# Will this change to a Trainium2 kernel pass its check?

The kernel runs 3 model parts in a row (nemotron, olmoe, olmo) on the 8 cores of one Trainium2 chip. It is written with Tile and Bass and kept as a source tree under src/, which a build step joins into one file. The check builds it, runs it in the instruction-level simulator with the race detector on, and compares the outputs with a reference. The source before the change passes.

## The change

~~~diff
--- a/src/nemotron/prenorm.py
+++ b/src/nemotron/prenorm.py
@@ -38,8 +38,8 @@
 def sums_low(p):
     nc, x, stat, scratch = p.nc, p.arena["n_x1"], p.arena["n_stat1"], p.arena["n_scr"]
     nc.scalar.activation(scratch[:], x[:], ACT.Copy, accum_out=stat[:, 0:1])
-    nc.gpsimd.tensor_scalar(stat[:, 60:61], stat[:, 0:1], 1.0 / c.D, None, ALU.mult)
-    nc.gpsimd.tensor_scalar(stat[:, 1:2], stat[:, 0:1], -1.0 / c.D, None, ALU.mult)
+    nc.vector.tensor_scalar(stat[:, 60:61], stat[:, 0:1], 1.0 / c.D, None, ALU.mult)
+    nc.vector.tensor_scalar(stat[:, 1:2], stat[:, 0:1], -1.0 / c.D, None, ALU.mult)
     nc.scalar.activation(scratch[:], x[:], ACT.Square, bias=stat[:, 1:2], accum_out=stat[:, 2:3])
     norms.rsqrt(p, stat[:, 61:62], stat[:, 2:3], 1.0 / c.D, c.EPS)
 def normalize_low(p):
--- a/src/schedule.py
+++ b/src/schedule.py
@@ -89,56 +89,66 @@
     n_attention.mix(p, NA, 0, (5, 6))
     n_attention.send(p, NA)
     n_qkv.rotate(p, NB, (0, 1))
-    for i in (1, 2):
-        n_attention.scores(p, i, (2, 3, 4))
-        n_attention.weights(p, i)
     n_prenorm.own_slice(p, (0, 1))
     p.gains.build(p, 7)
     n_prenorm.gains_behind(p)
-    n_out.run(p, NA, (2, 3, 7))
-    for i in (1, 2):
-        n_attention.mix(p, NB, i, (4, 5, 6))
+    n_attention.scores(p, 1, (2, 3))
+    n_attention.weights(p, 1)
+    warm.run(p, 6, 7)
+    n_out.run(p, NA, (0, 1, 7))
+    n_attention.scores(p, 2, (4, 5, 6))
+    n_attention.mix(p, NB, 1, (2, 3, 4))
+    n_attention.weights(p, 2)
+    n_attention.mix(p, NB, 2, (5, 6, 4))
     n_attention.send(p, NB)
-    e_prenorm.constants(p, (0, 1))
-    constants.run(p, 0)
-    warm.run(p, 10, 7)
+    warm.run(p, 8, 7)
     ps = n_ffn.up_fast(p, NA, 0)
     n_ffn.statistics(p, NA, 1)
     n_ffn.hidden(p, NA, ps, 0, 9, 0)
     n_out.run(p, NB, (4, 5, 6))
     p.stream.done("n_wo")
-    n_prenorm_unshift(p)
-    warm.run(p, 10, 7)
-    run_some(up := n_ffn.up_slow(p, NB, (4, 5, 6)), 1)
+    n_ffn.down_fast(p, NA, (1, 2, 3))
+    for lane in (NA, NB):
+        n_handover.unshift(p, lane)
+    e_prenorm.constants(p, (7, 0))
+    constants.run(p, 7)
+    up = n_ffn.up_slow(p, NB, (4, 5, 6))
+    run_some(up, 1)
     n_ffn.statistics(p, NB, 7)
+    run_some(up, 1)
+    n_handover.run(p, NA, 0)
     run_all(up)
     n_ffn.release(p, "up")
-    n_ffn.down_fast(p, NA, (1, 2, 3))
+def olmoe(p):
     down = n_ffn.down_slow(p, NB, (4, 5, 6))
-    run_some(down, 3)
-    n_handover.run(p, NA, 0)
-    p.filler.add(down)
-def n_prenorm_unshift(p):
-    for lane in (NA, NB):
-        n_handover.unshift(p, lane)
-def olmoe(p):
-    p.filler.run(4)
+    run_some(down, 2)
     e_prenorm.own_slice(p, EA)
     e_prenorm.run(p, EA)
     qk, v = e_qkv.multiply(p, EA, (0, 1))
     e_prenorm.statistics(p, EA, 2)
     e_qkv.send_sums(p, EA, qk, 3)
-    p.filler.finish()
-    n_ffn.release(p, "down")
-    n_ffn.send(p, NB)
     e_qkv.rotate(p, EA, v, 7)
+    run_some(down, 2)
     e_attention.norm(p, EA, 2)
     e_attention.scores(p, EA, (0,))
     e_attention.weights(p, EA)
+    run_some(down, 1)
     e_attention.mix(p, EA, (1, 3))
+    run_all(down)
+    n_ffn.release(p, "down")
+    n_ffn.send(p, NB)
+    e_out.run(p, EA, (0, 2))
+    p.filler.add(n_handover.output(p, NA, (5, 6)))
+    p.filler.run(4)
+    warm.run(p, 6, 7)
+    both = experts.up(p, EA, 0, (0, 1))
+    experts.statistics(p, EA, 2)
+    p.nc.scalar.preload_act_table(ACT.Silu)
+    experts.hidden(p, EA, 0, both)
     n_handover.run(p, NB, 4)
-    warm.run(p, 6, 7)
-    e_out.run(p, EA, (0, 2))
+    both = experts.up(p, EA, 1, (0, 1))
+    experts.hidden(p, EA, 1, both)
+    p.nc.scalar.preload_act_table_set(LN_EXP)
     e_prenorm.own_slice(p, EB)
     e_prenorm.run(p, EB)
     qk, v = e_qkv.multiply(p, EB, (4, 5))
@@ -146,33 +156,31 @@
     e_qkv.send_sums(p, EB, qk, 7)
     p.stream.done("e_wq", "e_wk", "e_wv")
     e_qkv.rotate(p, EB, v, 7)
-    both = experts.up(p, EA, 0, (0, 1))
-    experts.statistics(p, EA, 2)
-    p.nc.scalar.preload_act_table(ACT.Silu)
-    experts.hidden(p, EA, 0, both)
-    p.nc.scalar.preload_act_table_set(LN_EXP)
+    both = experts.up(p, EA, 2, (0, 1))
     e_attention.norm(p, EB, 6)
     e_attention.scores(p, EB, (4, 5))
     e_attention.weights(p, EB)
     e_attention.mix(p, EB, (6, 7, 4))
-    p.filler.add(n_handover.output(p, NA, (5, 6)))
+    p.nc.scalar.preload_act_table(ACT.Silu)
+    experts.hidden(p, EA, 2, both)
     p.filler.add(n_handover.output(p, NB, (5, 6)))
+    p.nc.scalar.preload_act_table_set(LN_EXP)
     p.filler.run(4)
     e_out.run(p, EB, (4, 7))
     p.stream.done("e_wo")
-    p.filler.run(4)
+    p.filler.finish()
+    both = experts.up(p, EB, 0, (2, 3))
+    p.stream.done("e_gate0", "e_up0")
     experts.statistics(p, EB, 4)
     p.nc.scalar.preload_act_table(ACT.Silu)
-    for e in range(4):
-        if e:
-            both = experts.up(p, EA, e, (0, 1))
-            experts.hidden(p, EA, e, both)
+    experts.hidden(p, EB, 0, both)
+    both = experts.up(p, EA, 3, (0, 1))
+    experts.hidden(p, EA, 3, both)
+    for e in range(1, 4):
         both = experts.up(p, EB, e, (2, 3))
         p.stream.done(f"e_gate{e}", f"e_up{e}")
         experts.hidden(p, EB, e, both)
-        p.filler.run(2)
-    p.nc.scalar.preload_act_table_set(LN_EXP)
-    p.filler.finish()
+    p.nc.scalar.preload_act_table_set(LN_EXP)
     experts.down_fast(p, EA, (0, 1))
     p.filler.add(experts.down_slow(p, EB, (2, 3)))
 def olmo(p):
~~~

## Review

The change reorders the nemotron and olmoe phases in src/schedule.py. What does the start of the schedule look like before the change, with its helpers?

~~~text
$ cat -n src/schedule.py | sed -n '1,80p'
1	import concourse.bass as bass
2	from src.common import consts, warm
3	from src.common.arena import Arena, Buf
4	from src.common.filler import Filler
5	from src.common.gains import Gains
6	from src.common.program import Program
7	from src.common.stream import Stream
8	from src.common.types import ACT, BF16, P
9	from src.nemotron import attention as n_attention
10	from src.nemotron import ffn as n_ffn
11	from src.nemotron import handover as n_handover
12	from src.nemotron import out_proj as n_out
13	from src.nemotron import plan as n_plan
14	from src.nemotron import prenorm as n_prenorm
15	from src.nemotron import qkv as n_qkv
16	from src.nemotron import config as n_config
17	from src.nemotron.config import A as NA, B as NB
18	from src.olmo import attention as o_attention
19	from src.olmo import cache
20	from src.olmo import config as o_config
21	from src.olmo import constants
22	from src.olmo import ffn as o_ffn
23	from src.olmo import finish
24	from src.olmo import out_proj as o_out
25	from src.olmo import plan as o_plan
26	from src.olmo import qkv as o_qkv
27	from src.olmoe import attention as e_attention
28	from src.olmoe import config as e_config
29	from src.olmoe.config import A as EA, B as EB
30	from src.olmoe import experts
31	from src.olmoe import handover as e_handover
32	from src.olmoe import out_proj as e_out
33	from src.olmoe import plan as e_plan
34	from src.olmoe import prenorm as e_prenorm
35	from src.olmoe import qkv as e_qkv
36	STAGES = n_plan.STAGES + e_plan.STAGES + o_plan.STAGES
37	SHARED = [
38	    Buf("x1A", (P, 8, 3 * NA.n), BF16, "n_hand", "e_up"),
39	    Buf("x1B", (P, 8, 3 * NB.n), BF16, "n_hand", "e_up"),
40	    Buf("n_out0", (P, 1536), BF16, "n_hand", "e_up"),
41	    Buf("n_out1", (P, 1536), BF16, "n_hand", "e_up"),
42	    Buf("x2A", (P, 8, 2 * EA.n), BF16, "e_hand", "o_out"),
43	    Buf("x2B", (P, 8, 2 * EB.n), BF16, "e_hand", "o_out"),
44	]
45	def loads(p):
46	    n_plan.attention_loads(p)
47	    n_plan.ffn_loads(p)
48	    e_plan.attention_loads(p)
49	    for e in range(4):
50	        e_plan.up_loads(p, e)
51	    for e in range(4):
52	        e_plan.down_loads(p, e)
53	    o_plan.turned_keys(p)
54	    for g in range(cache.GROUPS):
55	        o_plan.cache_load(p, "k", g)
56	    o_plan.qkv_loads(p)
57	    for g in range(cache.GROUPS):
58	        o_plan.cache_load(p, "v", g)
59	    o_plan.rest_loads(p)
60	def run_some(units, n):
61	    for _ in range(n):
62	        next(units, None)
63	def run_all(units):
64	    for _ in units:
65	        pass
66	LN_EXP = "natural_log_exp_and_others"
67	def nemotron(p):
68	    n_prenorm.load(p)
69	    p.stream.pump()
70	    consts.build(p.nc, p.arena)
71	    n_prenorm.load_late(p)
72	    p.gains.load(p)
73	    e_prenorm.load(p)
74	    constants.load(p)
75	    warm.run(p, 30, 7)
76	    n_prenorm.normalize_top(p)
77	    n_prenorm.sums_low(p)
78	    n_prenorm.normalize_low(p)
79	    n_prenorm.gains(p, 3)
80	    n_prenorm.turn(p, (4, 5, 6))
~~~

The lines showed SHARED buffers x1A, x1B, n_out0 and n_out1 living from stage n_hand to e_up. The part of schedule.py read so far holds the start of nemotron, which the change leaves alone. What do the lines from 161 to the end of the file hold?

~~~text
$ cat -n src/schedule.py | sed -n '161,240p'
161	    e_out.run(p, EB, (4, 7))
162	    p.stream.done("e_wo")
163	    p.filler.run(4)
164	    experts.statistics(p, EB, 4)
165	    p.nc.scalar.preload_act_table(ACT.Silu)
166	    for e in range(4):
167	        if e:
168	            both = experts.up(p, EA, e, (0, 1))
169	            experts.hidden(p, EA, e, both)
170	        both = experts.up(p, EB, e, (2, 3))
171	        p.stream.done(f"e_gate{e}", f"e_up{e}")
172	        experts.hidden(p, EB, e, both)
173	        p.filler.run(2)
174	    p.nc.scalar.preload_act_table_set(LN_EXP)
175	    p.filler.finish()
176	    experts.down_fast(p, EA, (0, 1))
177	    p.filler.add(experts.down_slow(p, EB, (2, 3)))
178	def olmo(p):
179	    p.filler.run(2)
180	    e_handover.run(p, EA, 4)
181	    p.filler.finish()
182	    p.stream.done(*(f"e_down{e}" for e in range(4)))
183	    experts.send(p, EB)
184	    p.filler.add(cache.turn_keys(p, (5, 6)))
185	    p.filler.run(10)
186	    o_qkv.run(p)
187	    p.filler.finish()
188	    o_attention.scores(p)
189	    o_attention.softmax(p)
190	    e_handover.run(p, EB, 5)
191	    o_attention.mix(p)
192	    run_all(e_handover.output(p, EA, (4, 5)))
193	    run_all(e_handover.output(p, EB, (4, 5)))
194	    o_out.run(p)
195	    p.nc.scalar.preload_act_table(ACT.Silu)
196	    o_ffn.up(p)
197	    p.nc.scalar.preload_act_table_set(LN_EXP)
198	    o_ffn.down(p, (6, 7))
199	    finish.run(p, (0, 1))
200	def run(tc, stack, ins, outs):
201	    nc = tc.nc
202	    first, last = STAGES[0], STAGES[-1]
203	    gains = Gains(n_config.GAINS + e_config.GAINS + o_config.GAINS)
204	    bufs = consts.plan(first, last) + gains.plan(first, "n_out", last) + n_plan.BUFS + e_plan.bufs("n_norm") + o_plan.bufs("n_norm") + SHARED
205	    arena = Arena(tc, stack, bufs, STAGES)
206	    p = Program(tc, nc, ins, outs, arena, Stream(tc, arena), Filler(), gains)
207	    print("arena", arena.top)
208	    pid = nc.gpsimd.partition_id()
209	    p.cols = lambda n: bass.ds(pid * n, n)
210	    nc.scalar.preload_act_table_set(LN_EXP)
211	    loads(p)
212	    with tc.manual_schedule():
213	        nemotron(p)
214	        olmoe(p)
215	        olmo(p)
~~~

The lines showed that all three model parts run under tc.manual_schedule and that one filler queue is drained at fixed spots; what the Arena does with stage names is not shown. How does Arena place buffers, and does it depend on the order in which code runs?

~~~text
$ cat -n src/common/arena.py | sed -n '1,80p'
1	from dataclasses import dataclass
2	from src.common.types import BANK, BYTES
3	USABLE = 207 * 1024
4	@dataclass(frozen=True)
5	class Buf:
6	    name: str
7	    shape: tuple
8	    dtype: object
9	    first: str
10	    last: str
11	    @property
12	    def nbytes(self):
13	        n = BYTES[self.dtype]
14	        for d in self.shape[1:]:
15	            n *= d
16	        return -(-n // 32) * 32
17	def solve(bufs, stages):
18	    at = {s: i for i, s in enumerate(stages)}
19	    placed, offsets = [], {}
20	    for b in sorted(bufs, key=lambda b: -b.nbytes):
21	        lo, hi = at[b.first], at[b.last]
22	        assert lo <= hi, b
23	        rivals = sorted((o, n) for o, n, l, h in placed if l <= hi and lo <= h)
24	        pos = 0
25	        for o, n in rivals:
26	            if pos + b.nbytes <= o:
27	                break
28	            pos = max(pos, o + n)
29	        placed.append((pos, b.nbytes, lo, hi))
30	        assert b.name not in offsets, b.name
31	        offsets[b.name] = pos
32	    return offsets, max(o + n for o, n, _, _ in placed)
33	class Arena:
34	    def __init__(self, tc, stack, bufs, stages):
35	        self.bufs = {b.name: b for b in bufs}
36	        self.offsets, self.top = solve(bufs, stages)
37	        self.pool = stack.enter_context(tc.sbuf_pool(name="arena", bufs=1))
38	        self.banks = stack.enter_context(tc.psum_pool(name="banks", bufs=1))
39	        self.tiles, self.count = {}, 0
40	    def __getitem__(self, name):
41	        if name not in self.tiles:
42	            b = self.bufs[name]
43	            self.tiles[name] = self.pool.tile(list(b.shape), b.dtype, name=name, offset=self.offsets[name])
44	        return self.tiles[name]
45	    def raw(self, shape, dtype, offset, name):
46	        return self.pool.tile(list(shape), dtype, name=name, offset=offset)
47	    def psum(self, bank, shape, dtype, name="ps"):
48	        assert 0 <= bank and bank * BANK < 8 * BANK
49	        self.count += 1
50	        return self.banks.tile(list(shape), dtype, name=f"{name}_{self.count}", offset=bank * BANK)
~~~

The changed order moves n_handover.run for both lanes and the output generators. What do these read and write?

~~~text
$ cat -n src/nemotron/handover.py | sed -n '1,80p'
1	from src.common import exchange
2	from src.common.types import ACT, ALU, BF16, F32, P
3	from src.nemotron import config as c
4	def run(p, lane, bank):
5	    nc, a, n = p.nc, p.arena, lane.n
6	    ps = a.psum(bank, (P, c.TILES, n), F32, "ysum")
7	    for r in range(8):
8	        nc.tensor.matmul(ps[:].rearrange("p i t -> p (i t)"), a["ident"][:], a[lane("n_recv")][:, r], start=r == 0, stop=r == 7)
9	    u, y = a[lane("n_u")], a[lane("n_y")]
10	    nc.vector.tensor_tensor(y[:].rearrange("p (i t) -> p i t", i=c.TILES), ps[:], u[:], ALU.add)
11	    exchange.gather(p.tc, (a[lane("x1")][:], y[:], exchange.SLOTS), stream=lane.stream)
12	def unshift(p, lane):
13	    mean = p.arena["n_meanb"][:, lane.cols].unsqueeze(1).to_broadcast((P, c.TILES, lane.n))
14	    p.nc.vector.tensor_tensor(p.arena[lane("n_u")][:], p.arena[lane("n_u")][:], mean, ALU.add)
15	def output(p, lane, banks):
16	    nc, a = p.nc, p.arena
17	    y = a[lane("x1")][:].rearrange("p r (i t) -> p (r i) t", i=c.TILES)
18	    half, turn = c.D // 2, 0
19	    for at, n in lane.blocks:
20	        for k in range(2):
21	            out = a[f"n_out{turn % 2}"][:n]
22	            turn += 1
23	            for q in range(2):
24	                ps = a.psum(banks[q % len(banks)], (n, 6, P), BF16, "out")
25	                for i in range(6):
26	                    nc.tensor.transpose(ps[:, i], y[:, 12 * k + 6 * q + i, at - lane.at : at - lane.at + n], a["ident"][:])
27	                nc.scalar.activation(out[:, 768 * q : 768 * (q + 1)], ps[:].rearrange("p i t -> p (i t)"), ACT.Copy)
28	                if q == 0:
29	                    yield
30	            nc.scalar.dma_start(out=p.outs[0][at : at + n, half * k : half * (k + 1)], in_=out)
31	            yield
~~~

The changed order interleaves experts.up and hidden of both lanes. Which tiles and PSUM banks do the functions of src/olmoe/experts.py use?

~~~text
$ cat -n src/olmoe/experts.py | sed -n '1,80p'
1	from src.common import exchange, matmul, norms
2	from src.common.types import ACT, ALU, F32, P
3	from src.olmoe import config as c
4	def statistics(p, lane, bank):
5	    nc, a, n = p.nc, p.arena, lane.n
6	    ps = a.psum(bank, (P, n), F32, "ss2")
7	    nc.tensor.matmul(ps[:], a["ones32"][:8, :], a[lane("e_st2all")][:], start=True, stop=True)
8	    r = a[lane("e_r2")]
9	    norms.rsqrt(p, r[:, 0], ps[:], 1.0 / c.D, c.EPS)
10	    nc.vector.tensor_tensor(r[:, 1:], a["e_gateb"][:, :, lane.cols], r[:, 0:1].to_broadcast((P, c.EXPERTS, n)), ALU.mult)
11	def up(p, lane, e, banks):
12	    nc, a, w = p.nc, p.arena, p.stream
13	    x = a[lane("e_ugall")][:].rearrange("p r (i t) -> p (r i) t", i=c.TILES)
14	    both = []
15	    for k, n in enumerate(("gate", "up")):
16	        ps = a.psum(banks[k], (P, c.FT, lane.n), F32, n)
17	        for f in range(c.FT):
18	            matmul.chain(nc, ps[:, f], ((w[f"e_{n}{e}"](j, P * f), x[:, j]) for j in range(c.CH)))
19	        both.append(ps)
20	    return both
21	def hidden(p, lane, e, both):
22	    nc, a, wide = p.nc, p.arena, (P, c.FT, lane.n)
23	    t, r = a[lane(f"e_t{e % 2}")], a[lane("e_r2")]
24	    nc.vector.tensor_tensor(t[:, 0], both[0][:], r[:, 0:1].to_broadcast(wide), ALU.mult)
25	    nc.scalar.activation(t[:, 0], t[:, 0], ACT.Silu)
26	    nc.vector.tensor_tensor(t[:, 1], both[1][:], r[:, 1 + e : 2 + e].to_broadcast(wide), ALU.mult)
27	    nc.vector.tensor_tensor(a[lane("e_hid")][:, c.FT * e : c.FT * (e + 1)], t[:, 0], t[:, 1], ALU.mult)
28	def down_fast(p, lane, banks):
29	    nc, a, w = p.nc, p.arena, p.stream
30	    n = 8 * c.TILES // len(banks)
31	    tiles = [a.psum(bank, (P, n, lane.n), F32, "down") for bank in banks]
32	    outs = [[t[:, i] for i in range(n)] for t in tiles]
33	    steps = [(e, k) for e in range(c.EXPERTS) for k in range(c.FT)]
34	    for e, k in steps:
35	        hid = a[lane("e_hid")][:, c.FT * e + k]
36	        terms = ((w[f"e_down{e}"](k, P * i), hid) for i in range(8 * c.TILES))
37	        matmul.wide(nc, outs, terms, (e, k) == steps[0], (e, k) == steps[-1])
38	    part = a[lane("e_part")][:].rearrange("p s (i t) -> p (s i) t", i=c.TILES)
39	    for i, t in enumerate(tiles):
40	        matmul.copy_out(nc, i, part[:, n * i : n * (i + 1)], t[:])
41	    send(p, lane)
42	def down_slow(p, lane, banks):
43	    nc, a, w = p.nc, p.arena, p.stream
44	    part = a[lane("e_part")][:].rearrange("p s (i t) -> p (s i) t", i=c.TILES)
45	    pairs = [(e, k) for e in range(c.EXPERTS) for k in range(c.FT)]
46	    for s in range(0, 8, 2):
47	        ps = a.psum(banks[s // 2 % len(banks)], (P, 2 * c.TILES, lane.n), F32, "down")
48	        for i in range(2 * c.TILES):
49	            at = P * (s * c.TILES + i)
50	            matmul.chain(nc, ps[:, i], ((w[f"e_down{e}"](k, at), a[lane("e_hid")][:, c.FT * e + k]) for e, k in pairs))
51	        yield
52	        matmul.copy_out(nc, s // 2, part[:, c.TILES * s : c.TILES * (s + 2)], ps[:])
53	def send(p, lane):
54	    exchange.scatter(p.tc, p.arena[lane("e_recv")][:], p.arena[lane("e_part")][:], stream=lane.stream)
~~~

The buffers and their stages are declared by the plans and by SHARED in src/schedule.py. From which stage to which does each nemotron buffer live?

~~~text
$ cat -n src/nemotron/plan.py | sed -n '1,80p'
1	from src.common.arena import Buf
2	from src.common.types import BF16, F32, P
3	from src.nemotron import config as c
4	STAGES = ["n_norm", "n_qkv", "n_attn", "n_out", "n_up", "n_down", "n_hand"]
5	LATE = "e_attn"
6	norm, qkv, attn, out, up, down, hand = STAGES
7	BUFS = [
8	    Buf("n_x0", (c.TOP, c.D), BF16, norm, norm),
9	    Buf("n_x1", (c.T - c.TOP, c.D), BF16, norm, norm),
10	    Buf("n_scr", (c.T - c.TOP, c.D), BF16, norm, norm),
11	    Buf("n_stat0", (c.TOP, 64), F32, norm, attn),
12	    Buf("n_stat1", (c.T - c.TOP, 64), F32, norm, attn),
13	    Buf("n_gbrow", (24, 256), BF16, norm, norm),
14	    Buf("n_gb", (P, 2, c.CH), F32, norm, norm),
15	    Buf("n_own0", (c.TOP, c.COLS), BF16, norm, attn),
16	    Buf("n_own1", (c.T - c.TOP, c.COLS), BF16, norm, attn),
17	    Buf("n_meanb", (P, c.T), F32, norm, LATE),
18	    Buf("n_xc", (P, c.TILES, c.T), F32, norm, up),
19	    Buf("n_h", (P, c.CH, c.T), BF16, norm, qkv),
20	    Buf("n_rope", (P, 2, 2, 2, c.ROPE_HALF), BF16, norm, qkv),
21	    Buf("n_cos", (64, c.T), BF16, norm, attn),
22	    Buf("n_sin", (64, c.T), BF16, norm, attn),
23	    Buf("n_qk", (P, c.HEADS + 1, c.T), BF16, qkv, attn),
24	    Buf("n_turn", (64, c.HEADS + 1, c.T), F32, qkv, attn),
25	    Buf("n_gw", (P, c.FT, 2), F32, up, hand),
26	]
27	for i, (at, n) in enumerate(c.BLOCKS):
28	    BUFS += [
29	        Buf(f"n_v{i}", (n, c.HD), BF16, qkv, out),
30	        Buf(f"n_s{i}", (n, c.HEADS, at + n), F32, attn, out),
31	        Buf(f"n_p{i}", (n, c.HEADS, at + n), BF16, attn, out),
32	        Buf(f"n_sm{i}", (n, 32), F32, attn, out),
33	    ]
34	    BUFS += [Buf(f"n_pT{i}{k}", (m, c.HEADS, n), BF16, attn, out) for k, (_, m) in enumerate(c.BLOCKS[: i + 1])]
35	for lane in (c.A, c.B):
36	    n, end = lane.n, hand if lane is c.A else LATE
37	    BUFS += [
38	        Buf(lane("n_mix"), (P, c.HEADS * n), BF16, attn, out),
39	        Buf(lane("n_mixall"), (P, 8, c.HEADS * n), BF16, attn, up),
40	        Buf(lane("n_u"), (P, c.TILES, n), F32, out, end),
41	        Buf(lane("n_sq"), (P, c.TILES, n), F32, out, up),
42	        Buf(lane("n_ug"), (P, c.TILES * lane.wide), BF16, norm, up),
43	        Buf(lane("n_ugall"), (P, 8, c.TILES * lane.wide), BF16, out, down),
44	        Buf(lane("n_st"), (1, 2 * n), F32, out, down),
45	        Buf(lane("n_stall"), (8, 2 * n), F32, out, down),
46	        Buf(lane("n_mr"), (P, 4, n), F32, up, down),
47	        Buf(lane("n_t0"), (P, 9 if lane is c.A else 3, n), F32, up, down),
48	        Buf(lane("n_t1"), (P, 9 if lane is c.A else 3, n), F32, up, down),
49	        Buf(lane("n_hid"), (P, c.FT, n), BF16, up, end),
50	        Buf(lane("n_part"), (P, 8, c.TILES * n), BF16, down, end),
51	        Buf(lane("n_recv"), (P, 8, c.TILES * n), BF16, down, end),
52	        Buf(lane("n_y"), (P, c.TILES * n), BF16, hand, end),
53	    ]
54	PARTS = 6
55	STEP = c.CH // PARTS
56	UP_STEP = 3
57	def attention_loads(p):
58	    s, ins = p.stream, p.ins
59	    for k in range(PARTS):
60	        for n, cols in (("q", c.COLS), ("k", c.HD), ("v", c.HD)):
61	            w = ins[f"nemotron_w_{n}"][:, :].rearrange("(a p b) n -> p a (b n)", p=P, b=2)
62	            s.load(f"n_w{n}{k}", w[:, 2 * k : 2 * k + 2], (P, 2, 2 * cols))
63	    s.load("n_wo", ins["nemotron_w_o"][:, :].rearrange("(j p) n -> p j n", p=P), (P, c.CH, c.COLS))
64	def ffn_loads(p):
65	    s, ins = p.stream, p.ins
66	    up = ins["nemotron_w_up"][:, :].rearrange("(j p) n -> p j n", p=P)
67	    for k in range(0, c.CH, UP_STEP):
68	        s.load(f"n_wup{k // UP_STEP}", up[:, k : k + UP_STEP, :], (P, UP_STEP, c.FF))
69	    down = ins["nemotron_w_down"][:, :].rearrange("(j p) n -> p j n", p=P)
70	    for k in range(c.FT):
71	        s.load(f"n_wdn{k}", down[:, k : k + 1, :], (P, 1, c.D), run=512)
~~~

The lines showed that n_uB, n_recvB and n_yB end at e_attn. The olmoe plan declares its own buffers. From which stage to which does each olmoe buffer live?

~~~text
$ cat -n src/olmoe/plan.py | sed -n '1,80p'
1	from src.common.arena import Buf
2	from src.common.types import BF16, F32, P
3	from src.olmoe import config as c
4	STAGES = ["e_norm", "e_qkv", "e_attn", "e_out", "e_up", "e_down", "e_hand"]
5	norm, qkv, attn, out, up, down, hand = STAGES
6	LATE = "o_attn"
7	def lane_bufs(lane):
8	    n = lane.n
9	    if lane is c.A:
10	        begin = late = {s: s for s in STAGES}
11	        end = hand
12	    else:
13	        begin = {norm: out, qkv: out, attn: out}
14	        late = {norm: up, qkv: up, attn: up, out: up, up: down, down: LATE, hand: LATE}
15	        end = LATE
16	    table = [
17	        ("e_xg", (P, c.CH, n), BF16, norm, qkv),
18	        ("e_sq", (P, c.CH, n), BF16, norm, qkv),
19	        ("e_rstdb", (P, n), F32, norm, qkv),
20	        ("e_rstdt", (n, 1), F32, norm, qkv),
21	        ("e_raw4", (P, 4, n), F32, qkv, qkv),
22	        ("e_sq4", (P, 4, n), F32, qkv, qkv),
23	        ("e_st", (1, 2 * n), F32, qkv, attn),
24	        ("e_stall", (8, 2 * n), F32, qkv, attn),
25	        ("e_rqk", (P, 2, n), F32, attn, attn),
26	        ("e_qg", (P, 4, n), BF16, qkv, attn),
27	        ("e_qr", (P, 4, n), F32, qkv, attn),
28	        ("e_qt", (P, 4, n), F32, qkv, attn),
29	        ("e_s", (n, c.HEADS, lane.at + n), F32, attn, attn),
30	        ("e_p", (n, c.HEADS, lane.at + n), BF16, attn, attn),
31	        ("e_sm", (n, 32), F32, attn, attn),
32	        ("e_mix", (P, c.HEADS * n), BF16, attn, out),
33	        ("e_mixall", (P, 8, c.HEADS * n), BF16, attn, out),
34	        ("e_x", (P, c.TILES, n), F32, norm, end),
35	        ("e_sq2", (P, c.TILES, n), F32, out, out),
36	        ("e_ug", (P, c.TILES * n), BF16, out, up),
37	        ("e_ugall", (P, 8, c.TILES * n), BF16, out, up),
38	        ("e_st2", (1, n), F32, out, up),
39	        ("e_st2all", (8, n), F32, out, up),
40	        ("e_r2", (P, 1 + c.EXPERTS, n), F32, up, up),
41	        ("e_t0", (P, 2, c.FT, n), F32, up, up),
42	        ("e_t1", (P, 2, c.FT, n), F32, up, up),
43	        ("e_hid", (P, c.EXPERTS * c.FT, n), BF16, up, down),
44	        ("e_part", (P, 8, c.TILES * n), BF16, down, end),
45	        ("e_recv", (P, 8, c.TILES * n), BF16, down, end),
46	        ("e_y", (P, c.TILES * n), BF16, hand, end),
47	    ]
48	    bufs = [Buf(lane(name), shape, dtype, begin.get(first, first), late.get(last, last)) for name, shape, dtype, first, last in table]
49	    for k, m in enumerate([48] if lane is c.A else [48, 80]):
50	        bufs.append(Buf(lane(f"e_pT{k}"), (m, c.HEADS, n), BF16, begin.get(attn, attn), late[attn]))
51	    return bufs
52	def bufs(begin):
53	    return [
54	        Buf("e_rope", (P, 2, 1, 2, c.HALF), BF16, begin, norm),
55	        Buf("e_cos", (P, c.T), BF16, begin, up),
56	        Buf("e_sin", (P, c.T), BF16, begin, up),
57	        Buf("e_gates", (P, c.EXPERTS), BF16, begin, norm),
58	        Buf("e_gateb", (P, c.EXPERTS, c.T), F32, begin, down),
59	        Buf("e_qk", (P, 4, c.T), BF16, attn, up),
60	        Buf("e_vA", (c.A.n, c.COLS), BF16, qkv, up),
61	        Buf("e_vB", (c.B.n, c.COLS), BF16, out, up),
62	        Buf("e_out0", (80, c.D), BF16, hand, LATE),
63	        Buf("e_out1", (80, c.D), BF16, hand, LATE),
64	        *lane_bufs(c.A),
65	        *lane_bufs(c.B),
66	    ]
67	def attention_loads(p):
68	    for n in "qkvo":
69	        w = p.ins[f"olmoe_w_{n}"][:, :].rearrange("(j p) n -> p j n", p=P)
70	        p.stream.load(f"e_w{n}", w, (P, c.CH, c.COLS))
71	def up_loads(p, e):
72	    for n in ("gate", "up"):
73	        w = p.ins[f"olmoe_w_{n}"][e].rearrange("(j p) f -> p j f", p=P)
74	        p.stream.load(f"e_{n}{e}", w, (P, c.CH, c.FF))
75	def down_loads(p, e):
76	    w = p.ins["olmoe_w_down"][e].rearrange("(k p) n -> p k n", p=P)
77	    p.stream.load(f"e_down{e}", w, (P, c.FT, c.D), run=512)
~~~

arena.py places Bufs by stage interval. The hazard is SBUF reuse by stage (n_qk, n_ugallB, n_recvB). What are the olmoe dimensions?

~~~text
$ cat -n src/olmoe/config.py | sed -n '1,60p'
1	from src.common.lanes import Lane
2	T = 128
3	D = 2048
4	CH = D // 128
5	HEADS = 2
6	COLS = D // 8
7	TILES = COLS // 128
8	EXPERTS = 4
9	FF = 512
10	FT = FF // 128
11	EPS = "eps5"
12	SCALE = 0.088388348
13	HALF = 64
14	ALL = ("core_a", "core_b", "hbm")
15	GAINS = [("olmoe_g_a", D), ("olmoe_g_qn", COLS), ("olmoe_g_kn", COLS), ("olmoe_g_m", COLS)]
16	SPEC = {
17	    "olmoe_w_q": (None, ALL),
18	    "olmoe_w_k": (None, ALL),
19	    "olmoe_w_v": (None, ALL),
20	    "olmoe_w_o": (None, ALL),
21	    "olmoe_g_qn": (ALL,),
22	    "olmoe_g_kn": (ALL,),
23	    "olmoe_g_m": (ALL,),
24	    "olmoe_w_gate": (ALL, None, None),
25	    "olmoe_w_up": (ALL, None, None),
26	    "olmoe_w_down": (ALL, None, None),
27	    "olmoe_gates": (None, ALL),
28	}
29	A = Lane("A", 0, 48, ((0, 48),), None)
30	B = Lane("B", 48, 80, ((48, 80),), "b")
~~~

The sizes of the nemotron Bufs also decide the arena offsets. What are the nemotron dimensions and lanes?

~~~text
$ cat -n src/nemotron/config.py | sed -n '1,60p'
1	from src.common.lanes import Lane
2	T = 192
3	TOP = 128
4	D = 3072
5	CH = D // 128
6	HEADS = 3
7	HD = 128
8	COLS = D // 8
9	TILES = COLS // 128
10	FF = 9216 // 8
11	FT = FF // 128
12	EPS = "eps5"
13	SCALE = 0.088388348
14	ROPE_HALF = 32
15	ALL = ("core_a", "core_b", "hbm")
16	SPEC = {
17	    "nemotron_w_q": (None, ALL),
18	    "nemotron_w_k": (None, ALL),
19	    "nemotron_w_v": (None, ALL),
20	    "nemotron_w_o": (None, ALL),
21	    "nemotron_g_m": (ALL,),
22	    "nemotron_b_m": (ALL,),
23	    "nemotron_w_up": (None, ALL),
24	    "nemotron_w_down": (ALL, None),
25	}
26	GAINS = [("nemotron_g_m", COLS), ("nemotron_b_m", COLS)]
27	A = Lane("A", 0, 48, ((0, 48),), None, extra=2)
28	B = Lane("B", 48, 144, ((48, 80), (128, 64)), "b")
29	BLOCKS = A.blocks + B.blocks
~~~

The lines gave the dimensions of both models. n_qk's life ends at n_attn while n_out Bufs such as n_uA now come first. Placement by arena.solve (worked by hand) puts n_recvB at 13824 to 20736 and e_ugallA at 18944 to 20480, and n_handover.run(NB) now comes after e_out.run(EA). What happens with a tile at a given offset that overlaps an older one is a question for the documents. Which pages describe release, overlap or manual_schedule?

~~~text
$ grep -rnE 'manual_schedule|overlap.*(tile|offset)|released tile|offset=' docs
(library or docs, not printed)
~~~

Whether e_out.run touches e_ugallA is decided in src/olmoe/out_proj.py. What does e_out.run write, and on which engines?

~~~text
$ cat -n src/olmoe/out_proj.py | sed -n '1,60p'
1	from src.common import exchange, matmul
2	from src.common.types import ACT, ALU, F32, P
3	from src.olmoe import config as c
4	def run(p, lane, banks):
5	    nc, a, w, n = p.nc, p.arena, p.stream, lane.n
6	    mix = a[lane("e_mixall")][:].rearrange("p r (h t) -> p (r h) t", h=c.HEADS)
7	    ps = a.psum(banks[0], (P, c.TILES, n), F32, "y")
8	    for i in range(c.TILES):
9	        matmul.chain(nc, ps[:, i], ((w["e_wo"](j, P * i), mix[:, j]) for j in range(c.CH)))
10	    x, ug = a[lane("e_x")], a[lane("e_ug")][:].rearrange("p (i t) -> p i t", i=c.TILES)
11	    nc.vector.tensor_tensor(x[:], ps[:], x[:], ALU.add)
12	    for i in range(c.TILES):
13	        nc.vector.tensor_scalar(ug[:, i], x[:, i], p.gains.f32(p, "olmoe_g_m")[:, i : i + 1], None, ALU.mult)
14	    sq = a[lane("e_sq2")]
15	    nc.scalar.activation(sq[:], x[:], ACT.Square)
16	    st = a.psum(banks[1], (1, n), F32, "st")
17	    matmul.chain(nc, st[:], ((a["ones32"][:, :1], sq[:, i]) for i in range(c.TILES)))
18	    nc.vector.tensor_copy(a[lane("e_st2")][:], st[:])
19	    sums = (a[lane("e_st2all")][:], a[lane("e_st2")][:], exchange.ROWS)
20	    exchange.gather(p.tc, (a[lane("e_ugall")][:], a[lane("e_ug")][:], exchange.SLOTS), sums, stream=lane.stream)
~~~

The grep pointed to docs/trainium-docs/programming-models/02-tile.md lines 48 to 61 on tile offsets, and e_out.run at line 20 gathers into e_ugallA. What follows when an older tile on shared bytes is read after the newer one is written?

~~~text
$ cat -n docs/trainium-docs/programming-models/02-tile.md | sed -n '46,68p'
(library or docs, not printed)
~~~

The documents say a tile's first write waits for the last use of older tiles on its bytes. Bytes 18944 to 20480 belong to e_ugallA and to n_recvB. Does the check report a cycle?

## Verdict

1. The change moves n_handover.run(NB) from before e_out.run(EA) to after experts.hidden(EA, 0). The Bufs in the plans keep their stages.
2. n_recvB lives n_down to e_attn (nemotron/plan.py 36, 51). arena.solve puts it at 13824, after n_partB (0 to 6912) and n_ugallB (6912 to 13824), so it ends at 20736. e_ugallA (1536 bytes, e_out to e_up) finds x1B to 13824, e_mixallB to 16384, e_ugallB to 18944, n_out0 from 20736; it lies at 18944 to 20480, inside n_recvB.
3. Before, handover.py line 8 read n_recvB ahead of the gather into e_ugallA (out_proj.py 20).
4. Now that gather must wait for the last use of n_recvB. That use is a PE matmul issued after experts.up(EA, 0), whose PE matmuls read e_ugallA (experts.py 13 to 18). Under manual_schedule PE keeps written order, so gather, up and handover wait on each other. This risk weighs most and fires.
5. scores(2) after n_out.run(NA): n_qk is at 12288 to 13824, where n_ugallB (n_out to n_down) keeps other n_out Bufs away; n_ugallB belongs to lane B, gathered later. Likely closed; n_out itself was not read.
6. x1A at 34560 to 36864 overlaps n_t0A, used earlier; n_ugallB lies under x1B, written later. n_yA was not placed: open.
7. The prenorm engine swap: open, likely harmless.

Forecast: deadlock.

## The check

~~~text
tile_stack_nemotron_olmoe_olmo.py: 42 modules, 1595 lines
E   concourse.bass_interp.DeadlockException: Deadlock detected!
E   Tile e_gate3_0_3085 (needed by I-6879, InstRemoteWaitInc from src/common/stream.py:83) is waiting for a slot of tag 'offset=80000 bytes=4096 bufs=1 align_bytes=32' of pool 'arena' (bufs=1); live tiles on the bytes of that tag's free slots: e_wq_0_779.
E   Tile e_ugallA_2581 (needed by I-2582, InstRemoteDMABroadcastHostgenTriggerAnt from src/common/exchange.py:7) is waiting for a slot of tag 'offset=18944 bytes=1536 bufs=1 align_bytes=32' of pool 'arena' (bufs=1); live tiles on the bytes of that tag's free slots: n_recvB_2531.
E   Tile e_st2A_2578 (needed by I-2579, InstTensorCopy from src/olmoe/out_proj.py:18) is waiting for a slot of tag 'offset=20480 bytes=192 bufs=1 align_bytes=32' of pool 'arena' (bufs=1); live tiles on the bytes of that tag's free slots: n_recvB_2531.
E   If tiles on the same bytes must be live at the same time, give one of them other bytes, for example with offset= or a larger ring window.
Core 0 deadlocked waiting for tile slot e_gate3_0_3085 (space=SB, bytes=524288, tag=Some("offset=80000 bytes=4096 bufs=1 align_bytes=32_arena_95")) in I-6879
Core 0 deadlocked waiting for tile slot e_ugallA_2581 (space=SB, bytes=196608, tag=Some("offset=18944 bytes=1536 bufs=1 align_bytes=32_arena_95")) in I-2582
Core 0 deadlocked waiting for tile slot e_st2A_2578 (space=SB, bytes=24576, tag=Some("offset=20480 bytes=192 bufs=1 align_bytes=32_arena_95")) in I-2579
(cores stuck: [0]; every core's waits and its program are in check.log)
1 failed
~~~

## Finding the cause

The check answered with a deadlock of tile slots: e_ugallA at 18944 and e_st2A at 20480 wait for n_recvB. A cure that keeps n_recvB longer raises the arena top and shrinks the stream. What do check.log and its arena line give as the top, and do other slot waits appear?

~~~text
$ grep -rnE '^arena|arena [0-9]+|is waiting for a slot|Error|not loaded' check.log
60202:E   Tile e_gate3_0_3085 (needed by I-6879, InstRemoteWaitInc from src/common/stream.py:83) is waiting for a slot of tag 'offset=80000 bytes=4096 bufs=1 align_bytes=32' of pool 'arena' (bufs=1); live tiles on the bytes of that tag's free slots: e_wq_0_779.
60203:E   Tile e_ugallA_2581 (needed by I-2582, InstRemoteDMABroadcastHostgenTriggerAnt from src/common/exchange.py:7) is waiting for a slot of tag 'offset=18944 bytes=1536 bufs=1 align_bytes=32' of pool 'arena' (bufs=1); live tiles on the bytes of that tag's free slots: n_recvB_2531.
60204:E   Tile e_st2A_2578 (needed by I-2579, InstTensorCopy from src/olmoe/out_proj.py:18) is waiting for a slot of tag 'offset=20480 bytes=192 bufs=1 align_bytes=32' of pool 'arena' (bufs=1); live tiles on the bytes of that tag's free slots: n_recvB_2531.
~~~

LATE is also a name in the plans, and n_meanb uses it. Where in src is LATE used?

~~~text
$ grep -rnE 'LATE|n_meanb|n_x1|n_scr|n_stat1|n_recv|n_hid|n_part|lane\("n_[uy]"\)' src
src/nemotron/handover.py:8:        nc.tensor.matmul(ps[:].rearrange("p i t -> p (i t)"), a["ident"][:], a[lane("n_recv")][:, r], start=r == 0, stop=r == 7)
src/nemotron/handover.py:9:    u, y = a[lane("n_u")], a[lane("n_y")]
src/nemotron/handover.py:13:    mean = p.arena["n_meanb"][:, lane.cols].unsqueeze(1).to_broadcast((P, c.TILES, lane.n))
src/nemotron/handover.py:14:    p.nc.vector.tensor_tensor(p.arena[lane("n_u")][:], p.arena[lane("n_u")][:], mean, ALU.add)
src/nemotron/plan.py:5:LATE = "e_attn"
src/nemotron/plan.py:9:    Buf("n_x1", (c.T - c.TOP, c.D), BF16, norm, norm),
src/nemotron/plan.py:10:    Buf("n_scr", (c.T - c.TOP, c.D), BF16, norm, norm),
src/nemotron/plan.py:12:    Buf("n_stat1", (c.T - c.TOP, 64), F32, norm, attn),
src/nemotron/plan.py:17:    Buf("n_meanb", (P, c.T), F32, norm, LATE),
src/nemotron/plan.py:36:    n, end = lane.n, hand if lane is c.A else LATE
src/nemotron/plan.py:40:        Buf(lane("n_u"), (P, c.TILES, n), F32, out, end),
src/nemotron/plan.py:49:        Buf(lane("n_hid"), (P, c.FT, n), BF16, up, end),
src/nemotron/plan.py:50:        Buf(lane("n_part"), (P, 8, c.TILES * n), BF16, down, end),
src/nemotron/plan.py:51:        Buf(lane("n_recv"), (P, 8, c.TILES * n), BF16, down, end),
src/nemotron/plan.py:52:        Buf(lane("n_y"), (P, c.TILES * n), BF16, hand, end),
src/nemotron/ffn.py:45:    nc.vector.scalar_tensor_tensor(a[lane("n_hid")][:, f0 : f0 + tiles], t[:], 0.0, t[:], ALU.max, ALU.mult)
src/nemotron/ffn.py:52:        hid = a[lane("n_hid")][:, k]
src/nemotron/ffn.py:55:    part = a[lane("n_part")][:].rearrange("p s (i t) -> p (s i) t", i=c.TILES)
src/nemotron/ffn.py:61:    part = a[lane("n_part")][:].rearrange("p s (i t) -> p s i t", i=c.TILES)
src/nemotron/ffn.py:66:            matmul.chain(nc, ps[:, i], ((w[f"n_wdn{k}"](0, at), a[lane("n_hid")][:, k]) for k in range(c.FT)))
src/nemotron/ffn.py:70:    exchange.scatter(p.tc, p.arena[lane("n_recv")][:], p.arena[lane("n_part")][:], stream=lane.stream)
src/nemotron/out_proj.py:8:    u, sq = a[lane("n_u")], a[lane("n_sq")]
src/nemotron/prenorm.py:12:    nc.sync.dma_start(out=a["n_x1"][:], in_=x[c.TOP :, :])
src/nemotron/prenorm.py:39:    nc, x, stat, scratch = p.nc, p.arena["n_x1"], p.arena["n_stat1"], p.arena["n_scr"]
src/nemotron/prenorm.py:46:    x, stat = p.arena["n_x1"], p.arena["n_stat1"]
src/nemotron/prenorm.py:65:    nc, a, mean = p.nc, p.arena, p.arena["n_meanb"]
src/olmoe/plan.py:6:LATE = "o_attn"
src/olmoe/plan.py:14:        late = {norm: up, qkv: up, attn: up, out: up, up: down, down: LATE, hand: LATE}
src/olmoe/plan.py:15:        end = LATE
src/olmoe/plan.py:62:        Buf("e_out0", (80, c.D), BF16, hand, LATE),
src/olmoe/plan.py:63:        Buf("e_out1", (80, c.D), BF16, hand, LATE),
~~~

The lines of check.log show three slots waiting, two of them on n_recvB, and no arena top. Keeping n_uB, n_recvB and n_yB up to e_up likely raises the top, so room for later weights matters. Where does src/olmo release or look up stream weights?

~~~text
$ grep -rnE 'stream\.done|stream\[|p\.stream$|w\[f?"|yield|def |GROUPS' src/olmo
src/olmo/constants.py:2:def load(p):
src/olmo/constants.py:7:def run(p, bank):
src/olmo/plan.py:5:def bufs(begin):
src/olmo/plan.py:42:def cache_load(p, what, g):
src/olmo/plan.py:45:def turned_keys(p):
src/olmo/plan.py:47:def qkv_loads(p):
src/olmo/plan.py:51:def rest_loads(p):
src/olmo/finish.py:5:def run(p, banks):
src/olmo/attention.py:4:def cached(h, b):
src/olmo/attention.py:7:def scores(p):
src/olmo/attention.py:9:    ps, kT = a.psum(3, (P, 2, c.PAIRS), F32, "sT"), p.stream["o_kT"]
src/olmo/attention.py:15:    p.stream.done("o_kT")
src/olmo/attention.py:31:def softmax(p):
src/olmo/attention.py:49:def mix(p):
src/olmo/attention.py:50:    nc, a, w = p.nc, p.arena, p.stream
src/olmo/attention.py:57:                v = w[f"o_v{g}"](k, P * part)
src/olmo/ffn.py:4:def up(p):
src/olmo/ffn.py:5:    nc, a, w = p.nc, p.arena, p.stream
src/olmo/ffn.py:11:            matmul.chain(nc, ps[:, f], ((w[f"o_{n}{j // 4}"](j % 4, P * f), x[:, j]) for j in range(c.CH)))
src/olmo/ffn.py:16:def down(p, banks):
src/olmo/ffn.py:17:    nc, a, w = p.nc, p.arena, p.stream
src/olmo/ffn.py:25:            matmul.chain(nc, ps[:, i], ((w[f"o_down{j // 2}"](j % 2, at), a["o_hid"][:, j]) for j in range(c.FT)))
src/olmo/cache.py:4:GROUPS = c.B // c.GROUP
src/olmo/cache.py:5:def turn_keys(p, banks):
src/olmo/cache.py:6:    nc, a, w = p.nc, p.arena, p.stream
src/olmo/cache.py:8:    kT = w["o_kT"].tiles[0]
src/olmo/cache.py:9:    for g in range(GROUPS):
src/olmo/cache.py:10:        raw = w[f"o_k{g}"]
src/olmo/cache.py:18:                yield
src/olmo/cache.py:20:        yield
src/olmo/out_proj.py:4:def run(p):
src/olmo/out_proj.py:5:    nc, a, w = p.nc, p.arena, p.stream
src/olmo/out_proj.py:9:        matmul.chain(nc, ps[:, i], ((w["o_wo"](j, P * i), mix[:, j]) for j in range(c.CH)))
src/olmo/out_proj.py:17:def add_normed(p, out, y, x, sq, r, gain):
src/olmo/qkv.py:4:def run(p):
src/olmo/qkv.py:5:    nc, a, w = p.nc, p.arena, p.stream
src/olmo/qkv.py:9:        tile, at = w["o_w" + "qkv"[i // 2]], P * (i % 2)
~~~

The earlier reading left the first use of n_ugallB and of the n_out Bufs open. Which tiles does the nemotron out_proj write, for lanes A and B?

~~~text
$ cat -n src/nemotron/out_proj.py | sed -n '1,40p'
1	from src.common import exchange, matmul
2	from src.common.types import ACT, ALU, F32, P
3	from src.nemotron import config as c
4	def run(p, lane, banks):
5	    nc, a, w, n = p.nc, p.arena, p.stream, lane.n
6	    mix = a[lane("n_mixall")][:].rearrange("p r (h t) -> p (r h) t", h=c.HEADS)
7	    gain = p.gains.f32(p, "nemotron_g_m")
8	    u, sq = a[lane("n_u")], a[lane("n_sq")]
9	    ug = a[lane("n_ug")][:].rearrange("p (i t) -> p i t", i=c.TILES)
10	    for i in range(c.TILES):
11	        ps = a.psum(banks[i % 2], (P, n), F32, "y")
12	        matmul.chain(nc, ps[:], ((w["n_wo"](j, P * i), mix[:, j]) for j in range(c.CH)))
13	        nc.vector.tensor_tensor(u[:, i], ps[:], a["n_xc"][:, i, lane.cols], ALU.add)
14	        nc.vector.tensor_scalar(ug[:, i, :n], u[:, i], gain[:, i : i + 1], None, ALU.mult)
15	        nc.scalar.activation(sq[:, i], u[:, i], ACT.Square)
16	    st = a.psum(banks[2], (1, 2, n), F32, "st")
17	    for k, x in enumerate((u, sq)):
18	        matmul.chain(nc, st[:, k], ((a["ones32"][:, :1], x[:, i]) for i in range(c.TILES)))
19	    nc.vector.tensor_copy(a[lane("n_st")][:], st[:].rearrange("p k t -> p (k t)"))
20	    sums = (a[lane("n_stall")][:], a[lane("n_st")][:], exchange.ROWS)
21	    exchange.gather(p.tc, (a[lane("n_ugall")][:], a[lane("n_ug")][:], exchange.SLOTS), sums, stream=lane.stream)
~~~

The change also sets gains_behind ahead of scores(1) and puts the two scalings of sums_low on the vector engine. Which tiles do sums_low and own_slice use?

~~~text
$ cat -n src/nemotron/prenorm.py | sed -n '36,115p'
36	    norms.rsqrt(p, stat[:, 61:62], stat[:, 61:62], 1.0, c.EPS)
37	    nc.vector.tensor_scalar(x[:], x[:], stat[:, 60:61], stat[:, 61:62], ALU.subtract, ALU.mult)
38	def sums_low(p):
39	    nc, x, stat, scratch = p.nc, p.arena["n_x1"], p.arena["n_stat1"], p.arena["n_scr"]
40	    nc.scalar.activation(scratch[:], x[:], ACT.Copy, accum_out=stat[:, 0:1])
41	    nc.vector.tensor_scalar(stat[:, 60:61], stat[:, 0:1], 1.0 / c.D, None, ALU.mult)
42	    nc.vector.tensor_scalar(stat[:, 1:2], stat[:, 0:1], -1.0 / c.D, None, ALU.mult)
43	    nc.scalar.activation(scratch[:], x[:], ACT.Square, bias=stat[:, 1:2], accum_out=stat[:, 2:3])
44	    norms.rsqrt(p, stat[:, 61:62], stat[:, 2:3], 1.0 / c.D, c.EPS)
45	def normalize_low(p):
46	    x, stat = p.arena["n_x1"], p.arena["n_stat1"]
47	    p.nc.vector.tensor_scalar(x[:], x[:], stat[:, 60:61], stat[:, 61:62], ALU.subtract, ALU.mult)
48	def turn(p, banks):
49	    nc, a, h = p.nc, p.arena, p.arena["n_h"]
50	    for turn, k in enumerate(range(0, c.CH, PER)):
51	        per = min(PER, c.CH - k)
52	        ps = a.psum(banks[turn % len(banks)], (P, per, c.T), BF16, "hT")
53	        for t, at, n in HALVES:
54	            for j in range(per):
55	                first = 256 * ((k + j) // 2) + (k + j) % 2
56	                nc.tensor.transpose(ps[:, j, at : at + n], a[f"n_x{t}"][:, first : first + 255 : 2], a["ident"][:n, :n])
57	        for j in range(per):
58	            i = k + j
59	            gain, bias = (a["n_gb"][:, k, i : i + 1] for k in range(2))
60	            if i % 2 == 0:
61	                nc.vector.tensor_scalar(h[:, i], ps[:, j], gain, bias, ALU.mult, ALU.add)
62	            else:
63	                nc.scalar.activation(h[:, i], ps[:, j], ACT.Identity, scale=gain, bias=bias)
64	def own_slice(p, banks):
65	    nc, a, mean = p.nc, p.arena, p.arena["n_meanb"]
66	    mb = a.psum(banks[0], (P, c.T), F32, "meanb")
67	    ps = a.psum(banks[1], (P, c.TILES, c.T), BF16, "ownT")
68	    for k, at, n in HALVES:
69	        stat, own = a[f"n_stat{k}"], a[f"n_own{k}"]
70	        nc.tensor.matmul(mb[:, at : at + n], stat[:, 60:61].to_broadcast((n, P)), a["ident32"][:n, :n], start=True, stop=True)
71	        for i in range(c.TILES):
72	            nc.tensor.transpose(ps[:, i, at : at + n], own[:, P * i : P * (i + 1)], a["ident"][:n, :n])
73	    nc.vector.tensor_copy(mean[:], mb[:])
74	    nc.vector.tensor_tensor(a["n_xc"][:], ps[:], mean[:].unsqueeze(1).to_broadcast((P, c.TILES, c.T)), ALU.subtract)
75	def tables(p, bank):
76	    a = p.arena
77	    rope.build(p, c.T, c.ROPE_HALF, a["n_rope"][:], a["n_cos"][:], a["n_sin"][:], bank)
~~~

The lines showed which lane tiles out_proj.py writes, and that own_slice writes n_meanb and n_xc; whether cache.py frees o_k tiles was not shown. With the patch below, x1A and n_y also start at n_down. Does the kernel then build and pass?

The message names e_ugallA at offset 18944 and e_st2A at 20480, both waiting for n_recvB. nemotron/plan.py ends n_recvB, n_uB and n_yB at LATE, e_attn, so arena.solve gives bytes of n_recvB (13824 to 20736) to Bufs that begin at e_out. The change moved n_handover.run(NB) in olmoe of schedule.py behind e_out.run(EA) and experts.hidden(EA, 0). The last read of n_recvB, a PE matmul in handover.py line 8, now follows matmuls that need e_ugallA. The wait for e_gate3 on e_wq stands behind the same block. The change also runs n_handover.run(NA) before up_slow(NB) ends, so the patch keeps x1A and n_y off the bytes of Bufs live in n_down such as n_t1B, which a new placement might otherwise share.

~~~diff
--- a/src/nemotron/plan.py
+++ b/src/nemotron/plan.py
@@ -34,10 +34,11 @@
     BUFS += [Buf(f"n_pT{i}{k}", (m, c.HEADS, n), BF16, attn, out) for k, (_, m) in enumerate(c.BLOCKS[: i + 1])]
 for lane in (c.A, c.B):
     n, end = lane.n, hand if lane is c.A else LATE
+    kept = hand if lane is c.A else "e_up"
     BUFS += [
         Buf(lane("n_mix"), (P, c.HEADS * n), BF16, attn, out),
         Buf(lane("n_mixall"), (P, 8, c.HEADS * n), BF16, attn, up),
-        Buf(lane("n_u"), (P, c.TILES, n), F32, out, end),
+        Buf(lane("n_u"), (P, c.TILES, n), F32, out, kept),
         Buf(lane("n_sq"), (P, c.TILES, n), F32, out, up),
         Buf(lane("n_ug"), (P, c.TILES * lane.wide), BF16, norm, up),
         Buf(lane("n_ugall"), (P, 8, c.TILES * lane.wide), BF16, out, down),
@@ -48,8 +49,8 @@
         Buf(lane("n_t1"), (P, 9 if lane is c.A else 3, n), F32, up, down),
         Buf(lane("n_hid"), (P, c.FT, n), BF16, up, end),
         Buf(lane("n_part"), (P, 8, c.TILES * n), BF16, down, end),
-        Buf(lane("n_recv"), (P, 8, c.TILES * n), BF16, down, end),
-        Buf(lane("n_y"), (P, c.TILES * n), BF16, hand, end),
+        Buf(lane("n_recv"), (P, 8, c.TILES * n), BF16, down, kept),
+        Buf(lane("n_y"), (P, c.TILES * n), BF16, down, kept),
     ]
 PARTS = 6
 STEP = c.CH // PARTS
--- a/src/schedule.py
+++ b/src/schedule.py
@@ -35,7 +35,7 @@
 from src.olmoe import qkv as e_qkv
 STAGES = n_plan.STAGES + e_plan.STAGES + o_plan.STAGES
 SHARED = [
-    Buf("x1A", (P, 8, 3 * NA.n), BF16, "n_hand", "e_up"),
+    Buf("x1A", (P, 8, 3 * NA.n), BF16, "n_down", "e_up"),
     Buf("x1B", (P, 8, 3 * NB.n), BF16, "n_hand", "e_up"),
     Buf("n_out0", (P, 1536), BF16, "n_hand", "e_up"),
     Buf("n_out1", (P, 1536), BF16, "n_hand", "e_up"),
~~~

The slot waits on n_recvB should go, and the arena top should rise from 63616 to about 73000 bytes. By hand simulation the stream likely still holds e_up2 at experts.up(EA, 2) and e_up3 at experts.up(EA, 3). The kernel likely builds and passes; the weakest point is the smaller room for olmo weights.

~~~text
tile_stack_nemotron_olmoe_olmo.py: 42 modules, 1596 lines
Relative error of output 0 in the simulator: 5.198e-03
Relative error of output 1 in the simulator: 5.937e-03
Relative error of output 2 in the simulator: 7.798e-03
1 passed
~~~

The fix was run again with one part left out at a time (lines of the changed kernel):
- src/nemotron/plan.py:37: needed; without it: E   NameError: name 'kept' is not defined
- src/nemotron/plan.py:40: not needed, the check passes without it.
- src/nemotron/plan.py:51: needed; without it: E   concourse.bass_interp.DeadlockException: Deadlock detected!
- src/schedule.py:38: not needed, the check passes without it.

What is left of the fix, which passes:

~~~diff
--- a/src/nemotron/plan.py
+++ b/src/nemotron/plan.py
@@ -34,6 +34,7 @@
     BUFS += [Buf(f"n_pT{i}{k}", (m, c.HEADS, n), BF16, attn, out) for k, (_, m) in enumerate(c.BLOCKS[: i + 1])]
 for lane in (c.A, c.B):
     n, end = lane.n, hand if lane is c.A else LATE
+    kept = hand if lane is c.A else "e_up"
     BUFS += [
         Buf(lane("n_mix"), (P, c.HEADS * n), BF16, attn, out),
         Buf(lane("n_mixall"), (P, 8, c.HEADS * n), BF16, attn, up),
@@ -48,8 +49,8 @@
         Buf(lane("n_t1"), (P, 9 if lane is c.A else 3, n), F32, up, down),
         Buf(lane("n_hid"), (P, c.FT, n), BF16, up, end),
         Buf(lane("n_part"), (P, 8, c.TILES * n), BF16, down, end),
-        Buf(lane("n_recv"), (P, 8, c.TILES * n), BF16, down, end),
-        Buf(lane("n_y"), (P, c.TILES * n), BF16, hand, end),
+        Buf(lane("n_recv"), (P, 8, c.TILES * n), BF16, down, kept),
+        Buf(lane("n_y"), (P, c.TILES * n), BF16, down, kept),
     ]
 PARTS = 6
 STEP = c.CH // PARTS
~~~

## Why

In src/nemotron/plan.py n_recvB ended at stage e_attn, and arena.solve placed e_ugallA at 18944 and e_st2A at 20480 on its bytes. The change to src/schedule.py put n_handover.run(NB), whose matmuls read n_recvB, behind e_out.run(EA), which writes both tiles, and behind experts.up(EA, 0), whose matmuls read e_ugallA. Tile's scheduler stopped at the build with both tiles waiting for n_recvB. With n_recvB and n_yB ending at e_up and both n_y Bufs starting at n_down, the check passed; without that part it deadlocked again. The runs do not separate n_recv from n_y, though the message names n_recvB.

In these runs, e_out.run(EA) ahead of the read of n_recvB failed while its tiles shared bytes with n_recvB; the kernel passed with the read first or with n_recvB kept to e_up.

Read before the verdict: src/schedule.py:1-80, src/schedule.py:161-240, src/common/arena.py:1-80, src/nemotron/handover.py:1-80, src/olmoe/experts.py:1-80, src/nemotron/plan.py:1-80, src/olmoe/plan.py:1-80, src/olmoe/config.py:1-60, src/nemotron/config.py:1-60, src/olmoe/out_proj.py:1-60, docs/trainium-docs/programming-models/02-tile.md:46-68.
